# Will this change to a Trainium2 kernel pass its check?

The kernel runs 3 model parts in a row (t5enc, olmod, granited) on the 8 cores of one Trainium2 chip. It is written with Tile and Bass and kept as a source tree under src/, which a build step joins into one file. The check builds it, runs it in the instruction-level simulator with the race detector on, and compares the outputs with a reference. The source before the change passes.

## The change

~~~diff
--- a/src/schedule.py
+++ b/src/schedule.py
@@ -33,7 +33,7 @@
 OLMOD = """
     load_output load_gate_up:4 softmax t5enc.D:1,0,2 weights values:0,10 t5enc.Z0 t5enc.D:1,2,4 values:10,12
     load_gate_up:16 mix t5enc.part:1 t5enc.G:13,17 granited.allocate output t5enc.G:17,21 load_down:6 norm_y t5enc.G:21,22
-    residual t5enc.G:22,25 residual_rows t5enc.Z1 hidden granited.load_early down t5enc.D2
+    residual t5enc.Z1 t5enc.rows:0 t5enc.G:22,25 residual_rows hidden granited.load_early down t5enc.D2
     granited.load_gate_up:0,3 granited.vectors granited.constants granited.keys:0,0,1,2 settle sum t5enc.part:2
     granited.own_gains granited.open_x
 """
@@ -41,8 +41,8 @@
     load_gate_up:0,7 load:0 t5enc.D3 t5enc.part:3 keys:0,3 olmod.norm first_x rope
     olmod.result:0 project:0 olmod.result:1 x attend:0 t5enc.Z2 t5enc.D4 load_x out:0 t5enc.Z3 t5enc.D5 mlp:0
     load_gate_up:1,7 tables idle:10 down:0 load:1 next:1 keys:1,0,1,2,3 idle:4 project:1 heard t5enc.part:4 t5enc.part:5
-    attend:1 idle:16 out:1 t5enc.Z4 idle:16
-    mlp:1 t5enc.Z5 load_gate_up:2,7 tables idle:10 down:1 load:2 next:2 t5enc.rows keys:2,0,1,2,3 idle:4 project:2
+    attend:1 idle:16 out:1 t5enc.rows:1 t5enc.Z4 idle:16
+    mlp:1 t5enc.Z5 load_gate_up:2,7 tables idle:10 down:1 load:2 next:2 t5enc.rows:2 keys:2,0,1,2,3 idle:4 project:2
     attend:2 t5enc.W0 t5enc.W1 t5enc.W2 t5enc.W3 t5enc.W4 t5enc.W5 idle:9 out:2 idle:9 mlp:2 idle:9 down:2
 """
 def program(kit, t5, ol, gr):
@@ -67,9 +67,9 @@
         t5.ring, t5.down_ring, t5.sums_ring = (arena.banks(f"t5enc {n}") for n in ("ffn", "down", "sums"))
         run("t5enc", FEED_FORWARD)
     t5.ring, t5.down_ring = arena.banks("t5enc late"), arena.banks("t5enc last")
-    with ex.block(olmod.block(ol, plan.late_landings(t5), 2)):
+    with ex.block(olmod.block(ol, plan.late_landings(t5, slice(0, 1)), 3)):
         run("olmod", OLMOD)
-    with ex.block(granited.block(gr, plan.late_landings(t5), 4)):
+    with ex.block(granited.block(gr, plan.late_landings(t5, slice(1, 3)), 5)):
         run("granited", GRANITED)
         see_all(kit.tc, kit.nc.sync, kit.stream.log, ex.log)
         run("granited", "finish")
--- a/src/t5enc/down.py
+++ b/src/t5enc/down.py
@@ -38,11 +38,11 @@
         L.nc.vector.tensor_tensor(out if r == 7 else y, y if r else x, parts[:, r, :], ALU.add)
 def arrive_out(L):
     L.ex.arrive(("out", 0), [out_view(L)], hold=True)
-def send_rows(L):
-    dst = out_rank0(L)
-    L.ex.to_rank0(("out", 1), lambda r: dst[:, r, :], out_slots(L), acquire=[dst])
+def send_rows(L, k):
+    dst = out_rank0(L, k)
+    L.ex.to_rank0(("out", 1 + k), lambda r: dst[:, r, :], out_slots(L, k), acquire=[dst])
 def store_out(L, i):
     rows = L.out[i * P : (i + 1) * P, :].rearrange("p (r c) -> p r c", r=8)
-    src = out_rank0(L)[:, :, span(i, 1, DC)]
+    src = out_rank0(L, i // 2)[:, :, span(i % 2, 1, DC)]
     on_rank0(L.tc, ENG.SP, lambda: L.nc.sync.dma_start(out=rows, in_=src))
 
--- a/src/t5enc/plan.py
+++ b/src/t5enc/plan.py
@@ -19,7 +19,7 @@
 SCRATCH = PT_O + N_PT * T * 2
 def allocate(L):
     a = L.arena
-    L.all_rows = L.nc.dram_tensor("t5_rows", [P, NT * D], BF16)[:, :]
+    L.pairs = [L.nc.dram_tensor(f"t5_rows{k}", [P, 2 * D], BF16)[:, :] for k in range(NT // 2)]
     e, f = a.zone("e"), a.zone("f")
     L.land, L.scratch = e("land", [LAND // 2]), f("scratch", [SCRATCH // 2])
     L.at_k = e.next
@@ -75,8 +75,8 @@
     return Block([*free, *(t[:] for t in (*L.xy, *L.ssq))], 2 * NT + len(SSQ_GROUPS) + 4)
 def next_landing(L, n):
     return cut(L.ssq[0], 0, [n], F32)[0:N_CORES]
-def late_landings(L):
-    return [L.land[:, XYRAW_O // 2 : XYRAW_O // 2 + 16], L.all_rows]
+def late_landings(L, pairs):
+    return [L.land[:, XYRAW_O // 2 : XYRAW_O // 2 + 16], *L.pairs[pairs]]
 def mix_view(L, i):
     return cut(L.mix01, 4 * KIB * i, [8, 2 * P]) if i < 2 else cut(L.land, MIX_O + 4 * KIB * (i - 2), [8, 2 * P])
 def xy_view(L, i):
@@ -90,12 +90,12 @@
     return L.w_gu[n][:, half, k, (j - SLICES[n][0]) * P : (j + 1 - SLICES[n][0]) * P]
 def out_view(L):
     return L.xy[0][0:NEXT, :].rearrange("p (r c) -> p r c", r=8)
-def out_rank0(L):
-    return L.all_rows.rearrange("p (r c) -> p r c", r=8)
+def out_rank0(L, k):
+    return L.pairs[k].rearrange("p (r c) -> p r c", r=8)
 def out_slot(L, i):
     return cut(L.land, ROWS_O + i * DC * 2, [DC])
-def out_slots(L):
-    return cut(L.land, ROWS_O, [NT * DC])
+def out_slots(L, k):
+    return cut(L.land, ROWS_O + k * 2 * DC * 2, [2 * DC])
 def out_rows(L, n):
     return out_view(L)[0:n].rearrange("b r c -> b (r c)")
 def ssq_group(i):
--- a/src/t5enc/steps.py
+++ b/src/t5enc/steps.py
@@ -108,7 +108,7 @@
         "J": lambda i: down.residual(L, i),
         "Z": lambda i, *part: down.total(L, i, *part),
         "I": lambda i: down.arrive_out(L),
-        "rows": lambda: down.send_rows(L),
+        "rows": lambda k: down.send_rows(L, k),
         "W": lambda i: down.store_out(L, i),
     }
 def steps(L):
~~~

## Review

The diff splits one transfer to rank 0, keyed ("out", 1), into three keyed ("out", 1 + k), and raises the last numbers passed to olmod.block and granited.block from 2 to 3 and from 4 to 5. Where are to_rank0, arrive, Block and late_landings defined and used across src/, and what are the counts passed to them?

~~~text
$ grep -rnE 'to_rank0|def arrive|late_landings|Block\(|\.block\(|def block|class Block|all_rows|out_rank0|out_slots?\(|ROWS_O|on_rank0' src
src/olmod/plan.py:68:def block(L, others, n):
src/olmod/plan.py:69:    return Block([*L.landings, *others], 4 + n)
src/olmod/steps.py:7:def block(L, others, n):
src/olmod/steps.py:8:    return plan.block(L, others, n)
src/schedule.py:60:    with ex.block(plan.block(t5)):
src/schedule.py:70:    with ex.block(olmod.block(ol, plan.late_landings(t5), 2)):
src/schedule.py:72:    with ex.block(granited.block(gr, plan.late_landings(t5), 4)):
src/common/routes.py:10:def on_rank0(tc, engine, do):
src/common/layout.py:13:def blocks(ap, n, size=P):
src/common/exchange.py:10:class Block(NamedTuple):
src/common/exchange.py:19:    def block(self, b):
src/common/exchange.py:34:    def arrive(self, key, aps, hold=False):
src/common/exchange.py:53:    def to_rank0(self, key, place, src, acquire=()):
src/granited/steps.py:10:def block(L, others, n):
src/granited/steps.py:11:    return Block([*L.landings, *others], len(L.landings) + n)
src/t5enc/down.py:5:from src.common.routes import on_rank0
src/t5enc/down.py:7:from src.t5enc.plan import out_rank0, out_slot, out_slots, out_view, part_out, part_view
src/t5enc/down.py:28:    L.nc.scalar.copy(out_slot(L, i), bank[:, 0:DC])
src/t5enc/down.py:30:    add(L, i, slice(0, P), lo, hi, out_slot(L, i))
src/t5enc/down.py:36:    parts, x, y = part_view(L, i)[rows], out_slot(L, i)[rows], L.sum[rows]
src/t5enc/down.py:39:def arrive_out(L):
src/t5enc/down.py:42:    dst = out_rank0(L)
src/t5enc/down.py:43:    L.ex.to_rank0(("out", 1), lambda r: dst[:, r, :], out_slots(L), acquire=[dst])
src/t5enc/down.py:46:    src = out_rank0(L)[:, :, span(i, 1, DC)]
src/t5enc/down.py:47:    on_rank0(L.tc, ENG.SP, lambda: L.nc.sync.dma_start(out=rows, in_=src))
src/t5enc/plan.py:12:ROWS_O = 20 * KIB
src/t5enc/plan.py:13:SST_O = ROWS_O + NT * DC * 2
src/t5enc/plan.py:22:    L.all_rows = L.nc.dram_tensor("t5_rows", [P, NT * D], BF16)[:, :]
src/t5enc/plan.py:72:def block(L):
src/t5enc/plan.py:75:    return Block([*free, *(t[:] for t in (*L.xy, *L.ssq))], 2 * NT + len(SSQ_GROUPS) + 4)
src/t5enc/plan.py:78:def late_landings(L):
src/t5enc/plan.py:79:    return [L.land[:, XYRAW_O // 2 : XYRAW_O // 2 + 16], L.all_rows]
src/t5enc/plan.py:93:def out_rank0(L):
src/t5enc/plan.py:94:    return L.all_rows.rearrange("p (r c) -> p r c", r=8)
src/t5enc/plan.py:95:def out_slot(L, i):
src/t5enc/plan.py:96:    return cut(L.land, ROWS_O + i * DC * 2, [DC])
src/t5enc/plan.py:97:def out_slots(L):
src/t5enc/plan.py:98:    return cut(L.land, ROWS_O, [NT * DC])
src/t5enc/steps.py:58:    def arrive_mix(i, hold=False):
~~~

The grep put Block and its block context at src/common/exchange.py:10 and 19, arrive at 34 and to_rank0 at 53; late_landings has two callers, src/schedule.py:70 and 72. Hazards so far: a Block count that no longer matches the arrivals, an acquire outside the block holding its landing, and slots at ROWS_O sent before they are written. What do block, arrive and to_rank0 do with the landings, the count and acquire?

~~~text
$ cat -n src/common/exchange.py | sed -n '1,75p'
1	from contextlib import contextmanager
2	from typing import NamedTuple
3	from concourse import mybir
4	from src.common.base import ENG, GROUPS
5	from src.common.order import forget
6	from src.common.routes import per_core
7	SLOTS = "R p f -> S p R f"
8	ONE_ROW = "R p f -> S (R p) f"
9	SLICES = "R p (S f) -> S p R f"
10	class Block(NamedTuple):
11	    landings: list
12	    exchanges: int
13	class Exchange:
14	    def __init__(self, tc):
15	        self.tc, self.nc, self.cc = tc, tc.nc, None
16	        self.log = []
17	        self.sent = {}
18	    @contextmanager
19	    def block(self, b):
20	        with self.tc.collective(replica_groups=GROUPS, shared_outs=b.landings, sems=b.exchanges) as self.cc:
21	            self.sem, self.owed, self.sent = {}, {}, dict(self.sent)
22	            yield self
23	            assert len(self.sem) == b.exchanges
24	        self.cc = None
25	    def _sem(self, key):
26	        if key not in self.sem:
27	            self.sem[key] = self.cc.sems[len(self.sem)]
28	        return self.sem[key]
29	    def send(self, key, dst, src, pattern=SLOTS, how="repeat"):
30	        inc = self.cc.remote_dma_broadcast_einops(dst, src, remote_sem=self._sem(key), **{how: pattern})
31	        self.owed[key] = self.owed.get(key, 0) + inc
32	        self.sent.setdefault(key, []).append(self.cc.last_trigger)
33	        self.log.append(self.cc.last_trigger.ins.name)
34	    def arrive(self, key, aps, hold=False):
35	        mark = self.cc.wait_inc(self.sem[key], self.owed[key], acquire=aps, block_collective=hold)
36	        self.log.append(mark.ins.name)
37	        return mark
38	    def gather(self, key, dst, src, pattern=SLOTS):
39	        self.send(key, dst, src, pattern)
40	        self._arrive_alone(key, dst)
41	        return dst
42	    def gather_later(self, key, dst, src, pattern=SLOTS):
43	        self.send(key, dst, src, pattern)
44	        return lambda: self.forget_own_send(key, self.arrive(key, [dst], hold=True))
45	    def scatter(self, key, dst, src, pattern):
46	        self.send(key, dst, src, pattern, how="rearrange")
47	        self._arrive_alone(key, dst)
48	    def _arrive_alone(self, key, dst):
49	        self.nc.gpsimd.nop()
50	        self.forget_own_send(key, self.arrive(key, [dst]))
51	    def received(self, key):
52	        return lambda inst: self.forget_own_send(key, inst)
53	    def to_rank0(self, key, place, src, acquire=()):
54	        sem = self._sem(key)
55	        for rank, target, masks in per_core(self.tc, ENG.Pool):
56	            self.cc.remote_dma(
57	                place(rank), src, remote_sem=sem, pid=target.pnc, routing_id=target.rid, dma_engine_mask=masks[rank]
58	            )
59	            if rank == 0:
60	                self.cc.wait_inc(sem, sum(m.bit_count() for m in masks), acquire=list(acquire))
61	    def forget_own_send(self, key, inst):
62	        for trigger in self.sent[key]:
63	            forget(
64	                self.tc, inst, trigger, "the arrivals cover this core's own block",
65	                query=mybir.DependencyQuery.ANY_SYNC,
66	            )
67	    def settle(self, *sources):
68	        for t in sources:
69	            self.nc.gpsimd.memset(t[0:1, 0:1], 0.0)
~~~

exchange.py lines 20 to 28 and 53 to 60 answer that: landings become shared_outs, the count must equal the distinct keys used (assert at 23), and in to_rank0 rank 0 alone calls wait_inc, with acquire and without block_collective. Open: stale slots when rows:k sends, landing life, counts. From the hunk in src/schedule.py: which steps precede rows:0, rows:1 and rows:2 in each block, and where did Z1 stand?

~~~text
$ cat -n src/schedule.py | sed -n '1,80p'
1	from src.common.handover import keep_rows
2	from src.common.order import see_all
3	from src.common.script import Runner
4	from src.granited import steps as granited
5	from src.granited.config import B as GRANITED_ROWS
6	from src.olmod import steps as olmod
7	from src.olmod.config import B as OLMOD_ROWS
8	from src.t5enc import plan
9	from src.t5enc import steps as t5enc
10	START = """
11	    B6 T0 U0 B1 T1 U1 B1 K0 T2 R0 K1 E0 R1 U2 E1 T3 K2 R2 E2 U3 T4 K3 R3 U4 E3 T5 K4 R4 K5 E4 U5
12	    R5 E5 Q0 V0
13	"""
14	ATTENTION = """
15	    S0 Q2 S1 Q1 P0 V5 S2 V1 P1 V4 S3 V3 P2 S4 V2 P3 S5 A0 Q3 A1 N0 P4 M0 A2 P5 S6 Q4 S7 A3 N1
16	    Q5 P6 M1 S8 A4 Y0 P7 A5 S9 N2 O0 P8 A6 X0 S10 H1 A7 M2 N3 P9 S11 O1
17	"""
18	LAST_ATTENTION = """
19	    A8 M3 A9 N4 P10 Y3 P11 X1 M4 A10 A11 F00 N5 O2 O3 M5
20	"""
21	FIRST_HIDDEN = """
22	    F01 X2 F02 F03 X3 F04 O4 O5 X4 X5
23	"""
24	FEED_FORWARD = """
25	    sent load_down olmod.allocate olmod.load_qkv olmod.load_keys:12 olmod.rows
26	    L1 G:0,2 C:2,3 G:2,4 C:4,5 G:4,5 olmod.load_values:1 L2 L3 G:5,7 J0 D0 part:0,0 sent L4 L5 G:7,9 first_rows sent
27	    part:0,1 J1 olmod.masks G:9,11 olmod.keys:0 J2 G:11,13 olmod.load_values:5 olmod.keys:1 J3 I0 olmod.x
28	    olmod.turn_x olmod.keys:2 olmod.rotation olmod.queries olmod.keys:3 olmod.squares sent olmod.gain olmod.keys:4
29	    J4 olmod.keys:5 olmod.new_values olmod.load_values:10 olmod.no_tokens olmod.place_values J5 olmod.keys:6
30	    olmod.rotate olmod.tables olmod.keys:7,8 olmod.norm_qk olmod.keys:9 olmod.place_qk olmod.keys:10,11
31	    olmod.scores olmod.load_values:12 olmod.late
32	"""
33	OLMOD = """
34	    load_output load_gate_up:4 softmax t5enc.D:1,0,2 weights values:0,10 t5enc.Z0 t5enc.D:1,2,4 values:10,12
35	    load_gate_up:16 mix t5enc.part:1 t5enc.G:13,17 granited.allocate output t5enc.G:17,21 load_down:6 norm_y t5enc.G:21,22
36	    residual t5enc.G:22,25 residual_rows t5enc.Z1 hidden granited.load_early down t5enc.D2
37	    granited.load_gate_up:0,3 granited.vectors granited.constants granited.keys:0,0,1,2 settle sum t5enc.part:2
38	    granited.own_gains granited.open_x
39	"""
40	GRANITED = """
41	    load_gate_up:0,7 load:0 t5enc.D3 t5enc.part:3 keys:0,3 olmod.norm first_x rope
42	    olmod.result:0 project:0 olmod.result:1 x attend:0 t5enc.Z2 t5enc.D4 load_x out:0 t5enc.Z3 t5enc.D5 mlp:0
43	    load_gate_up:1,7 tables idle:10 down:0 load:1 next:1 keys:1,0,1,2,3 idle:4 project:1 heard t5enc.part:4 t5enc.part:5
44	    attend:1 idle:16 out:1 t5enc.Z4 idle:16
45	    mlp:1 t5enc.Z5 load_gate_up:2,7 tables idle:10 down:1 load:2 next:2 t5enc.rows keys:2,0,1,2,3 idle:4 project:2
46	    attend:2 t5enc.W0 t5enc.W1 t5enc.W2 t5enc.W3 t5enc.W4 t5enc.W5 idle:9 out:2 idle:9 mlp:2 idle:9 down:2
47	"""
48	def program(kit, t5, ol, gr):
49	    ex, arena = kit.ex, kit.arena
50	    run = Runner({
51	        "t5enc": t5enc.steps(t5),
52	        "olmod": olmod.steps(ol) | {"x": lambda: keep_rows(kit.nc, plan.out_rows(t5, OLMOD_ROWS), ol.xn[:])},
53	        "granited": granited.steps(gr) | {"x": lambda: granited.take_x(gr, ol.res[0:GRANITED_ROWS, :])},
54	    })
55	    t5enc.open_layer(t5)
56	    ol.ss_all, gr.before = plan.next_landing(t5, 2 * OLMOD_ROWS), ol
57	    olmod.open_layer(ol)
58	    run("t5enc", START)
59	    t5enc.late_constants(t5)
60	    with ex.block(plan.block(t5)):
61	        plan.attention_banks(t5)
62	        run("t5enc", ATTENTION)
63	        t5.ring = arena.banks("t5enc last attention")
64	        run("t5enc", LAST_ATTENTION)
65	        t5.ring = arena.banks("t5enc first hidden")
66	        run("t5enc", FIRST_HIDDEN)
67	        t5.ring, t5.down_ring, t5.sums_ring = (arena.banks(f"t5enc {n}") for n in ("ffn", "down", "sums"))
68	        run("t5enc", FEED_FORWARD)
69	    t5.ring, t5.down_ring = arena.banks("t5enc late"), arena.banks("t5enc last")
70	    with ex.block(olmod.block(ol, plan.late_landings(t5), 2)):
71	        run("olmod", OLMOD)
72	    with ex.block(granited.block(gr, plan.late_landings(t5), 4)):
73	        run("granited", GRANITED)
74	        see_all(kit.tc, kit.nc.sync, kit.stream.log, ex.log)
75	        run("granited", "finish")
~~~

Exchange lines 53 to 60 showed that the send reads src on Pool and that no wait on the slots is written there. From the hunk in src/t5enc/down.py: which step writes the slot of each row tile i, does it write in place in that slot, and what do total with a part and send_rows then read?

~~~text
$ cat -n src/t5enc/down.py | sed -n '1,48p'
1	from src.common.base import ALU, ENG, P
2	from src.common.evacuate import copier
3	from src.common.exchange import SLICES
4	from src.common.layout import span
5	from src.common.routes import on_rank0
6	from src.t5enc.config import D, DC, DVE_ONLY, N_HID, NEXT, NF
7	from src.t5enc.plan import out_rank0, out_slot, out_slots, out_view, part_out, part_view
8	WIDE = 512
9	def down(L, i, lo=0, hi=D // WIDE):
10	    for q in range(lo, hi):
11	        bank = (L.ring if i in DVE_ONLY else L.down_ring).bank()
12	        for j in range(NF):
13	            hid, w = L.hid[i % N_HID][:, span(j, 1)], L.w_d[:, j, span(q, 1, WIDE)]
14	            L.nc.tensor.matmul(bank[:], hid, w, start=j == 0, stop=j == NF - 1)
15	        out = part_out(L, i)[:, span(q, 1, WIDE // DC), :]
16	        copier(L.nc, 0 if i in DVE_ONLY else q + 1)(out, bank[:].rearrange("p (s c) -> p s c", c=DC))
17	def send(L, i, half=None):
18	    rows = {None: slice(0, P), 0: slice(0, NEXT), 1: slice(NEXT, P)}[half]
19	    src = part_out(L, i)[rows].rearrange("p s c -> p (s c)")
20	    L.ex.scatter(("part", i, half), part_view(L, i)[rows], src, SLICES)
21	def residual(L, i):
22	    bank = L.sums_ring.bank()
23	    for m in range(DC // P):
24	        L.nc.tensor.matmul(
25	            bank[:, span(m, 1)], L.xyraw[:, m, span(i, 1)], L.const.ident[:],
26	            start=m == 0, stop=m == 1, skip_group_check=True,
27	        )
28	    L.nc.scalar.copy(out_slot(L, i), bank[:, 0:DC])
29	def total(L, i, lo=0, hi=8):
30	    add(L, i, slice(0, P), lo, hi, out_slot(L, i))
31	def first_rows(L):
32	    rows = slice(0, NEXT)
33	    add(L, 0, rows, 0, 8, L.mine0[rows])
34	    L.ex.send(("out", 0), out_view(L), L.mine0[rows])
35	def add(L, i, rows, lo, hi, out):
36	    parts, x, y = part_view(L, i)[rows], out_slot(L, i)[rows], L.sum[rows]
37	    for r in range(lo, hi):
38	        L.nc.vector.tensor_tensor(out if r == 7 else y, y if r else x, parts[:, r, :], ALU.add)
39	def arrive_out(L):
40	    L.ex.arrive(("out", 0), [out_view(L)], hold=True)
41	def send_rows(L):
42	    dst = out_rank0(L)
43	    L.ex.to_rank0(("out", 1), lambda r: dst[:, r, :], out_slots(L), acquire=[dst])
44	def store_out(L, i):
45	    rows = L.out[i * P : (i + 1) * P, :].rearrange("p (r c) -> p r c", r=8)
46	    src = out_rank0(L)[:, :, span(i, 1, DC)]
47	    on_rank0(L.tc, ENG.SP, lambda: L.nc.sync.dma_start(out=rows, in_=src))
~~~

The earlier grep put ROWS_O, all_rows, out_slots and late_landings in src/t5enc/plan.py at lines 12, 22, 97 and 78. Where do the slots lie in land, which other tile or view of land overlaps bytes 20 KIB upward, and what does the block of t5enc list as landings with its count?

~~~text
$ cat -n src/t5enc/plan.py | sed -n '1,80p'
1	from src.common.arena import cut
2	from src.common.base import BF16, F32, KIB, N_CORES, P
3	from src.common.exchange import Block
4	from src.t5enc.config import (
5	    DC, DH, HEADS, KT_D, N_HID, N_PB, N_PT, N_SN, N_XY, NEXT, NF, NT, SLICES, SSQ_GROUPS, STRIP, T, D,
6	)
7	MIX_O = 0
8	PART_O = 0
9	SEND_O = 8 * KIB
10	XYRAW_O = 16 * KIB
11	SUM_O = 19 * KIB
12	ROWS_O = 20 * KIB
13	SST_O = ROWS_O + NT * DC * 2
14	LAND = 24 * KIB
15	SN_O = 0
16	PB_O = SN_O + N_SN * T * 4
17	PT_O = PB_O + N_PB * T * 2
18	JUNK_O = PT_O
19	SCRATCH = PT_O + N_PT * T * 2
20	def allocate(L):
21	    a = L.arena
22	    L.all_rows = L.nc.dram_tensor("t5_rows", [P, NT * D], BF16)[:, :]
23	    e, f = a.zone("e"), a.zone("f")
24	    L.land, L.scratch = e("land", [LAND // 2]), f("scratch", [SCRATCH // 2])
25	    L.at_k = e.next
26	    w_k, w_q, w_v = (e(name, [KT_D, DC]) for name in ("w_k", "w_q", "w_v"))
27	    L.w_qkv = [w_q, w_k, w_v]
28	    L.xt, L.xyraw = cut(L.land, 0, [KT_D, T]), cut(L.land, XYRAW_O, [2, T])
29	    L.junk = cut(L.scratch, JUNK_O, [D])
30	    x, xy = a.zone("b"), a.zone("b")
31	    L.x = [x(f"x{i}", [D]) for i in range(NT)]
32	    L.xy = [xy(f"xy{i}", [16 * P]) for i in range(NT)]
33	    weights, down = a.zone("d"), a.zone("c")
34	    L.w_gu = [weights(f"w_gu{lo}", [2, KT_D, (hi - lo) * P]) for lo, hi in SLICES]
35	    L.w_d = down("w_d", [NF, D])
36	    attention(L, a.zone("a"))
37	    strips, ffn = a.zone("g"), a.zone("g")
38	    L.bias = [strips(f"bias{h}", [STRIP]) for h in range(HEADS)]
39	    feed_forward(L, ffn, a.zone("h"))
40	def attention(L, z):
41	    L.w_o = z("w_o", [KT_D, DC])
42	    L.qt, L.kt = z("qt", [2, T]), z("kt", [2, T])
43	    L.rb = z("rb", [T], F32)
44	    L.xs, L.xres = z("xs", [NT, DC]), z("xres", [2, T])
45	    L.mixq = [z(f"mixq{n}", [DC]) for n in range(2)]
46	    L.mixt = [z(f"mixt{n}", [2 * P]) for n in range(2)]
47	    L.xyp = [z(f"xyp{n}", [2 * P]) for n in range(N_XY)]
48	    L.sq = [z(f"sq{n}", [2 * P]) for n in range(N_XY)]
49	    L.ssqcol = [z(f"ssqcol{n}", [32]) for n in range(2)]
50	    L.ssqrow = [z(f"ssqrow{n}", [32 * len(group)]) for n, group in enumerate(SSQ_GROUPS)]
51	    L.v = z("v", [NT, HEADS, DH + 1])
52	    L.flip = z("flip", [P])
53	    L.g_a, L.g_af, L.g_m = z("g_a", [KT_D]), z("g_af", [KT_D], F32), z("g_m", [2])
54	    L.ssx, L.rstd, L.split = z("ssx", [NT], F32), z("rstd", [NT], F32), z("split", [NT, 2])
55	    L.nmax = z("nmax", [2 * 2 * NT], F32)
56	    L.rinv = z("rinv", [NT, HEADS], F32)
57	    z.next = z.hi - 32
58	    L.mhalf = z("mhalf", [1], F32)
59	def feed_forward(L, z, sums):
60	    L.hid = [z(f"hid{n}", [NF * P]) for n in range(N_HID)]
61	    L.gu = [z(f"gu{n}", [2 * P]) for n in range(3)]
62	    L.gl = [z(f"gl{n}", [P]) for n in range(3)]
63	    L.rb2 = [z(f"rb2_{n}", [P], F32) for n in range(N_HID)]
64	    L.sst = cut(L.land, SST_O, [2, 8, 32])
65	    L.sum, L.mine0 = cut(L.land, SUM_O, [DC], F32), cut(L.land, SST_O, [DC])
66	    L.ssq = [sums(f"ssq_in{n}", [8 * 32 * len(group)]) for n, group in enumerate(SSQ_GROUPS)]
67	    L.ssq2, L.rstd2, L.split2 = sums("ssq2", [NT, 8], F32), sums("rstd2", [NT], F32), sums("split2", [NT, 2])
68	def attention_banks(L):
69	    a = L.arena
70	    L.pt_bank, (L.o_bank,), L.s = a.fixed("t5enc exps"), a.fixed("t5enc products"), a.fixed("t5enc scores", 1024)
71	    L.ring = a.banks("t5enc attention")
72	def block(L):
73	    L.mix01 = L.arena.tile("mix01", [P, 2 * 8 * 2 * P], BF16, L.at_k)
74	    free = [L.land[:, LAND // 2 - 16 :], L.mix01[:]]
75	    return Block([*free, *(t[:] for t in (*L.xy, *L.ssq))], 2 * NT + len(SSQ_GROUPS) + 4)
76	def next_landing(L, n):
77	    return cut(L.ssq[0], 0, [n], F32)[0:N_CORES]
78	def late_landings(L):
79	    return [L.land[:, XYRAW_O // 2 : XYRAW_O // 2 + 16], L.all_rows]
80	def mix_view(L, i):
~~~

schedule.py lines 34 to 45 answer it: Z0 and the moved Z1 precede rows:0, Z2 and Z3 precede rows:1, Z4 and Z5 precede rows:2; down.py line 38 writes slot i at r == 7. plan.py puts slots at 20 KIB, below SST_O. Counts of the late blocks are open. From olmod/plan.py:68 of the grep: what landings and exchanges does the olmod block hold, and what lies around it?

~~~text
$ cat -n src/olmod/plan.py | sed -n '10,85p'
10	SENDS, DIAG = 512, 2560
11	def places(L):
12	    L.v_dram = L.nc.dram_tensor("v_new_rows", [B, NL], BF16)
13	    a, b, d, e, f = (L.arena.zone(z) for z in "abdef")
14	    L.at_w, L.at_rows = a.slots(W, 3), a.next
15	    q, k, new = ([at, at + GROUP] for at in L.at_w)
16	    e.next = e.hi - 6 * GROUP
17	    land, out, last = (e.slots(GROUP, 2) for _ in range(3))
18	    b, d, f = b.slots(GROUP, 6), d.slots(GROUP, 10), f.slots(GROUP, 6)
19	    L.at_keys = [*last, *out, *land, *f]
20	    L.at_values = [b[1], *d[:4], *q, *k, b[0], *last]
21	    L.at_out, L.at_new, L.at_landing, L.at_exps = out[0], new, land, f[4]
22	    L.at_gate_up = [*f[:4], *d[:4], *last, *b[:2], *q, *k]
23	    L.at_down = [d[4], d[6], out[0], f[5], new[0]]
24	    L.at_x1n, L.at_sg, L.at_z = d[8], b[4], b[5]
25	    L.kc, L.vc, L.kt, L.wg, L.wu = [], [], {}, [], []
26	def early(L):
27	    z = L.arena.zone("a")
28	    z.next = L.at_rows
29	    L.xn = z("xn", [D], parts=B)
30	    L.at_vn = z.next
31	    L.row_b, L.row_g = z("row_b", [6, 128], parts=1), z("row_g", [2, NL], parts=1)
32	    L.at_b = z.next
33	    L.rot = z("rot", [128], F32)
34	    L.xt = z("xt", [DC, B])
35	    L.sq = z("sq", [2 * HL, B])
36	    L.ss_mine = z("ss_mine", [2 * B], F32, parts=1)
37	    L.at_qt = z.next
38	    L.qkg, L.qk_rot = z("qkg", [2 * HL, B], F32), z("qk_rot", [2 * HL, B], F32)
39	    masks(L, L.arena.zone("h", SENDS))
40	    L.tp, L.ps = L.arena.banks("olmod transposes"), L.arena.banks("olmod projections")
41	def new_tiles(L):
42	    a = L.arena.tile
43	    L.v_new = a("v_new", [128, NG, HD], BF16, L.at_new[0])
44	    L.kt_new = a("kt_new", [128, NG, GP, SG], BF16, L.at_new[1])
45	    L.r_qk = a("r_qk", [128, 2, B], F32, L.at_new[1] + bytes_of([NG, GP, SG], BF16))
46	def late(L):
47	    a = L.arena
48	    L.tp, L.ps = a.banks("olmod late transposes"), a.banks("olmod late")
49	    L.a_all, L.z_all = (a.tile(n, [B, N_CORES, NL], BF16, at) for n, at in zip(("a_all", "z_all"), L.at_landing))
50	    L.b_all = L.d_all = a.tile("b_all", [B, N_CORES, ROW], F32, L.at_b)
51	    L.landings = [t[:] for t in (L.a_all, L.b_all, L.z_all)]
52	    softmax(L)
53	    z = a.zone("a")
54	    z.next = L.at_new[1]
55	    L.mixt, L.ss_a = z("mixt", [HL, B]), z("ss_a", [1], F32, B)
56	    L.gains = z("gains", [2, NL], parts=B)
57	    L.junk = [z(f"junk{n}", [128], parts=B) for n in range(2)]
58	    at = z.next
59	    L.mt_all = z("mt_all", [DC, B])
60	    L.x1t = a.tile("x1t", [128, DC, B], BF16, at)
61	    sends = a.zone("h", SENDS)
62	    L.a_mine, L.b_mine, L.d_mine = (
63	        a.tile(n, [B, width], dtype, sends.take(-(-bytes_of([width], dtype) // ALIGN) * ALIGN))
64	        for n, width, dtype in (("a_mine", NL, BF16), ("b_mine", ROW, F32), ("d_mine", ROW, F32))
65	    )
66	    L.diag = a.tile("diag", [B, B], BF16, a.zones["h"][0] + DIAG)
67	    L.res = a.tile("res", [B, D], BF16, L.at_rows)
68	def block(L, others, n):
69	    return Block([*L.landings, *others], 4 + n)
70	def masks(L, z):
71	    L.mask_a = z("mask_a", [NT, GP])
72	    L.qm = z("qm", [NR, NT, 32])
73	    L.mask_b = z("mask_b", [5, GP, SG])
74	    L.perm_f, L.perm = z("perm_f", [NR, NT, GP], F32), z("perm", [NR, NT, GP])
75	    L.cols = z("cols", [8], F32)
76	    L.eps, L.r_a, L.ss_m = z("eps", [1], F32), z("r_a", [1], F32, B), z("ss_m", [1], F32, B)
77	def softmax(L):
78	    a = L.arena
79	    columns, z, over = a.zone("a"), a.zone("f"), a.zone("f")
80	    columns.next, z.next, over.next = L.at_vn + NL * 2, L.at_exps, L.at_exps
81	    L.mx, L.shift = columns("mx", [5], F32), columns("shift", [1], F32)
82	    L.sums = z("sums", [5], F32)
83	    L.e, L.et = z("e", [NJ1 * 128]), z("et", [NJ1, PAIRS])
84	    L.den, L.rden = z("den", [1], F32), z("rden", [PAIRS], F32)
85	    L.hid = [over(f"hid{k}", [HC], parts=B) for k in range(2)]
~~~

exchange.py line 23 makes every block use exactly its count of keys, so the list of keys decides the counts 3 and 5. Which calls to send, gather, gather_later, scatter, arrive and settle exist in src/, and which code names part_view?

~~~text
$ grep -rnE 'ex\.(send|gather|gather_later|scatter|arrive|received|settle|to_rank0)|landings|part_view|\.land\b|zone\("e"\)|zones?\b.*=|PART_O|SEND_O' src
src/olmod/down.py:36:    L.ex.scatter("z", L.z_all[:], L.z_mine[:], SLICES)
src/olmod/down.py:54:    L.ex.gather("d", L.d_all[:], L.d_mine[:])
src/olmod/attn.py:56:    L.ex.gather("a", L.a_all[:], L.a_mine[:])
src/olmod/rows.py:22:    L.ex.received(key)(L.nc.vector.tensor_reduce(sums, rows[:, :, NL // 2 :], AXXY, ALU.add))
src/olmod/plan.py:51:    L.landings = [t[:] for t in (L.a_all, L.b_all, L.z_all)]
src/olmod/plan.py:69:    return Block([*L.landings, *others], 4 + n)
src/olmod/steps.py:49:    L.ex.settle(L.a_mine, L.b_mine)
src/olmod/qkv.py:27:    L.ex.gather("ss", L.ss_all, L.ss_mine[:], ONE_ROW)
src/olmod/residual.py:17:        transposed(L.nc, out, chunks[here], eye, bank, half, L.ex.received("a"))
src/olmod/residual.py:23:    L.hear_b = L.ex.gather_later("b", L.b_all[:], L.b_mine[:])
src/olmod/residual.py:34:    L.ex.received("b")(L.nc.vector.tensor_copy(L.a_all[:], bf16_rows(L.b_all)))
src/olmod/residual.py:47:    L.ex.received("b")(plus(L.nc, L.x1n[:], bf16_rows(L.b_all), L.r_a[:], x))
src/schedule.py:70:    with ex.block(olmod.block(ol, plan.late_landings(t5), 2)):
src/schedule.py:72:    with ex.block(granited.block(gr, plan.late_landings(t5), 4)):
src/common/arena.py:7:        self.zones, at = {}, 0
src/common/arena.py:10:            self.zones[name] = (at, at + size)
src/common/arena.py:15:    def zone(self, name, skip=0):
src/common/exchange.py:11:    landings: list
src/common/exchange.py:20:        with self.tc.collective(replica_groups=GROUPS, shared_outs=b.landings, sems=b.exchanges) as self.cc:
src/granited/mlp.py:10:        accumulate(L.nc, y[:, B * t : B * t + B], pairs, each=L.ex.received(("mix", l)))
src/granited/mlp.py:18:    each = L.ex.received(("xm", l))
src/granited/mlp.py:28:    L.ex.gather(("hid", l), L.got["hid", l][:], ht[:])
src/granited/mlp.py:40:        accumulate(L.nc, y[:, B * t : B * t + B], pairs, each=L.ex.received(("hid", l)))
src/granited/attn.py:64:    L.ex.gather(("mix", l), L.got["mix", l][:], mt[:].rearrange("p t b -> p (t b)"))
src/granited/plan.py:13:    landings(L, f, last)
src/granited/plan.py:44:def landings(L, z, last):
src/granited/plan.py:54:    L.landings = [t[:] for t in L.got.values()]
src/granited/steps.py:11:    return Block([*L.landings, *others], len(L.landings) + n)
src/granited/steps.py:20:        qkv.project(L, l, L.got["xa", l], sums, L.ex.received(("xa", l)))
src/granited/steps.py:34:    L.ex.gather(("last", 0), got[:], L.osb[:].rearrange("b q t -> b (q t)"))
src/granited/residual.py:35:    L.ex.gather((kind, l), L.got[kind, l][:], pay[:])
src/granited/residual.py:46:    L.ex.gather((kind + "_ss", l), L.got[kind + "_ss", l][:], row[:], ONE_ROW)
src/granited/residual.py:53:    row_sums(L.nc, ss[:, 0:B], L.const.ones[0:8, :], blocks(rows, 2, B), L.ex.received((kind + "_ss", l)))
src/t5enc/down.py:7:from src.t5enc.plan import out_rank0, out_slot, out_slots, out_view, part_out, part_view
src/t5enc/down.py:20:    L.ex.scatter(("part", i, half), part_view(L, i)[rows], src, SLICES)
src/t5enc/down.py:34:    L.ex.send(("out", 0), out_view(L), L.mine0[rows])
src/t5enc/down.py:36:    parts, x, y = part_view(L, i)[rows], out_slot(L, i)[rows], L.sum[rows]
src/t5enc/down.py:40:    L.ex.arrive(("out", 0), [out_view(L)], hold=True)
src/t5enc/down.py:43:    L.ex.to_rank0(("out", 1), lambda r: dst[:, r, :], out_slots(L), acquire=[dst])
src/t5enc/plan.py:8:PART_O = 0
(61 lines in all)
~~~

exchange.py line 20 passes the landings to tc.collective, and to_rank0 relies on remote_dma and wait_inc there. A landing in DRAM that leaves its block, and a semaphore taken again by the next block, stay open. Where does the library define collective, remote_dma, wait_inc and the treatment of shared_outs and sems?

~~~text
$ grep -rnE 'def collective|def remote_dma|def wait_inc|shared_outs|block_collective|class .*Collective' lib/concourse
(library or docs, not printed)
~~~

The greps listed the keys: olmod has a, b, z and d plus part 1, part 2 and now out 1, so 4 + 3; granited has its landings plus part 3 to 5 and out 2 and 3, so 5. The count hazard is closed. The library grep pointed to tile.py:603 onward. What does it demand of a slot whose wait runs on one rank, and what orders its release?

~~~text
$ cat -n lib/concourse/tile.py | sed -n '603,682p'
(library or docs, not printed)
~~~

tile.py 603 to 681 showed that a collective's ready signal waits, by value, until the announced arrivals are in on three sets of slots: its own, those of the previous collective that shares its token, and on trn2 some of earlier ones that wait_inc has named since; settled slots are excepted. src/common/exchange.py 59 to 60 announces out 1 on rank 0 alone, and the grep shows to_rank0 called at down.py:43 alone, formerly in the last block. How does wait_inc, at tile.py:727 of the grep, count announcements made in one core's arm?

~~~text
$ cat -n lib/concourse/tile.py | sed -n '683,762p'
(library or docs, not printed)
~~~

tile.py 756 to 760 answers: the arms of a core switch may differ in what they announce on one slot, and the join brings the smaller totals up to the largest, so rank 0 alone announcing is allowed. Open: does one slot more per block, drawn from the ring at exchange.py:27, still fit; is per_core a core switch; does part_view keep Z1 and its parts apart?

~~~text
$ grep -rnE 'collective_sem|n_sems|sems=|TileContext|SwitchCoreId|def per_core|yield|def part_view|def part_out|PART_O|SEND_O|SSQ_GROUPS =|\bNT\b.* = |^NT|L\.got|got\[|LAYERS|def forget|hear_b|"part"|stream=|entry=' src
src/olmod/config.py:22:NT = 4
src/olmod/steps.py:31:    L.hear_b()
src/olmod/loads.py:55:        yield t, src, PIECE
src/olmod/loads.py:62:        yield t, columns[:, :, q, :], None
src/olmod/residual.py:23:    L.hear_b = L.ex.gather_later("b", L.b_all[:], L.b_mine[:])
src/common/order.py:3:def forget(tc, inst, target, reason, **kw):
src/common/routes.py:4:def per_core(tc, engine):
src/common/routes.py:5:    for arm in tc.SwitchCoreId([engine], n=ARMS):
src/common/routes.py:9:        yield rank, PhysicalAddress.from_phys(cores[0], node_id=arm.node_id_4), masks
src/common/routes.py:11:    for arm in tc.SwitchCoreId([engine], n=ARMS):
src/common/exchange.py:20:        with self.tc.collective(replica_groups=GROUPS, shared_outs=b.landings, sems=b.exchanges) as self.cc:
src/common/exchange.py:22:            yield self
src/common/exchange.py:61:    def forget_own_send(self, key, inst):
src/granited/config.py:2:LAYERS = 3
src/granited/mlp.py:7:    y, wo, mix = L.ps.bank("yo"), L.w[l, "o"], L.got["mix", l]
src/granited/mlp.py:13:    nc, xa, gu = L.nc, L.got["xm", l], L.ps.bank("gu")
src/granited/mlp.py:28:    L.ex.gather(("hid", l), L.got["hid", l][:], ht[:])
src/granited/mlp.py:31:    y, hid = L.ps.bank("yd"), L.got["hid", l]
src/granited/attn.py:64:    L.ex.gather(("mix", l), L.got["mix", l][:], mt[:].rearrange("p t b -> p (t b)"))
src/granited/plan.py:3:from src.granited.config import B, D, E, KTW, LAYERS, OWN
src/granited/plan.py:36:    L.gains, L.half_gains = z("gains", [2, LAYERS, 2]), z("half_gains", [2, LAYERS, 2], F32)
src/granited/plan.py:45:    L.got = {}
src/granited/plan.py:46:    for l in range(LAYERS):
src/granited/plan.py:50:            L.got[kind, l] = z(f"{kind}{l}", shape)
src/granited/plan.py:51:    for kind, l in [key for key in L.got if key[0][0] == "x"]:
src/granited/plan.py:52:        L.got[kind + "_ss", l] = L.arena.tile(f"{kind}{l}_ss", [8, 2 * B], BF16, z.take(256))
src/granited/plan.py:53:    L.got["last", 0] = L.arena.tile("in_last", [B, 8, OWN], BF16, last)
src/granited/plan.py:54:    L.landings = [t[:] for t in L.got.values()]
src/granited/plan.py:60:    L.p, L.part = z("p", [KTW]), z("part", [P], F32, E)
src/granited/steps.py:20:        qkv.project(L, l, L.got["xa", l], sums, L.ex.received(("xa", l)))
src/granited/steps.py:33:    got = L.got["last", 0]
src/granited/steps.py:34:    L.ex.gather(("last", 0), got[:], L.osb[:].rearrange("b q t -> b (q t)"))
src/granited/steps.py:35:    store_rows([L.nc.scalar], L.out, got[:].rearrange("b r n -> b (r n)"))
src/granited/loads.py:6:from src.granited.config import HOLDS, LANES, LAYERS, O_BEHIND, OWN, PIECE
src/granited/loads.py:21:        yield f"k{n}", L.k_ring, (1, 2048), [(slice(0, 1), k[:, n : n + 1])]
src/granited/loads.py:22:    yield "kv", L.kv_ring, (2, 8, 128), [(0, rows["w_k"]), (1, rows["w_v"])]
src/granited/loads.py:23:    yield "q", L.q_ring, (8, 512), quarters(8, rows["w_q"])
src/granited/loads.py:24:    yield "v", L.v_ring, (16, 256), quarters(16, v)
src/granited/loads.py:27:            yield "o", L.o_ring, (16, 256), quarters(16, by_tile(ins["w_o"][l]))
src/granited/loads.py:29:        yield f"gu{n}", L.gu_ring, (2, 1, 1024), [(m, rows[w][:, n : n + 1]) for m, w in sides]
(57 lines in all)
~~~

routes.py 5 and 11 show per_core and on_rank0 as core switches; the printed lines did not show part_view's body, which stays open. Granited/plan.py 45 to 54 gives a landing per key for three layers, so its block is the larger. The count is that of the Block (exchange.py:20); the slots come from the ring named at tile.py:604. How many slots has that ring, and what does collective refuse?

~~~text
$ grep -rnE 'COLLECTIVE_[A-Z_]*SEM[A-Z_]* *=|num_collective_sem|collective_sem[a-z_]*(: int|=[0-9]| = [0-9])|collective_ring|ring slots|len\(self\._?collective_sem|sems (>|<=) |collective_semaphores?\(' lib/concourse
(library or docs, not printed)
~~~

The grep found a default of 8 collective semaphores at tile.py:1478 and a cap compared at tile.py:2042, but not the number this kernel sets, so whether one more slot fits stays open. The part_view body also stays open. Does the changed kernel pass its check when run?

## Verdict

1. The change splits t5_rows and its single send into three pairs: rows:0 in the olmod block, rows:1 and rows:2 in the granited block; Z1 moves ahead of rows:0.
2. Unwritten slots: down.py 29 to 38 writes slot i in total. Z0 and Z1 precede rows:0, Z2 and Z3 rows:1, Z4 and Z5 rows:2 (schedule.py 34 to 45). Z1 still follows part:1 at line 35. Closed.
3. Offsets: slot i starts at ROWS_O + i * DC * 2 (plan.py 96); pair k starts at ROWS_O + k * 2 * DC * 2, the slot 2k. store_out reads pair i // 2, column block i % 2. Closed.
4. Counts: exchange.py 23 requires exact use. Olmod adds part 1, part 2 and out 1 to 4; granited adds part 3, 4, 5 and out 2, 3 to its landings. 3 and 5 match. Closed.
5. Landings: pair 0 is declared in olmod, pairs 1 and 2 in granited, where each is sent.
6. Deadlock or semaphore race: rank 0 alone announces. tile.py 756 to 760 allows totals that differ between the arms of a core switch, and by tile.py 611 to 615 a ready signal waits until the arrivals announced on the slots it takes are in, settled slots excepted; without block_collective Pool does not execute the marker of a slot (tile.py 745 to 747). Closed on those lines.
7. Open: the size of the semaphore ring against one more slot per block, and the body of part_view. Both weigh little: the moved Z1 makes its reads, and its writes of L.sum and slot 1, earlier, and a refusal over the ring is less likely. The change likely passes.

Forecast: passes.

## The check

~~~text
tile_stack_t5enc_olmod_granited.py: 50 modules, 2309 lines
Relative error of output 0 in the simulator: 4.475e-03
Relative error of output 1 in the simulator: 6.726e-03
Relative error of output 2 in the simulator: 7.566e-03
1 passed
~~~

## What the pass rests on

The result answers yes: the changed kernel passed with relative errors 4.475e-03, 6.726e-03 and 7.566e-03; the ring and part_view were not shown. Slots 0 and 1 are read by rows:0, and down.py 28 puts the bare residual there before total replaces it. Does the pass rest on Z1 standing ahead of rows:0 in src/schedule.py?

The order of Z1 ahead of rows:0 in OLMOD makes the send of pair 0 read slot 1 after total has replaced it. Slot 1 already holds the residual copied by J1 (down.py 28, schedule.py 27), so the read is of written memory of the same tile. With the two steps swapped, Tile should order the write of Z1 behind the send instead of ahead of it. Rank 0 should then store row tile 1 without the eight summed parts, with no race and no deadlock: wrong values in one output.

~~~diff
--- a/src/schedule.py
+++ b/src/schedule.py
@@ -33,7 +33,7 @@
 OLMOD = """
     load_output load_gate_up:4 softmax t5enc.D:1,0,2 weights values:0,10 t5enc.Z0 t5enc.D:1,2,4 values:10,12
     load_gate_up:16 mix t5enc.part:1 t5enc.G:13,17 granited.allocate output t5enc.G:17,21 load_down:6 norm_y t5enc.G:21,22
-    residual t5enc.Z1 t5enc.rows:0 t5enc.G:22,25 residual_rows hidden granited.load_early down t5enc.D2
+    residual t5enc.rows:0 t5enc.Z1 t5enc.G:22,25 residual_rows hidden granited.load_early down t5enc.D2
     granited.load_gate_up:0,3 granited.vectors granited.constants granited.keys:0,0,1,2 settle sum t5enc.part:2
     granited.own_gains granited.open_x
 """
~~~

Wrong values: the build and the run should finish without a race, the t5enc output, likely output 0, should exceed its tolerance because row tile 1 lacks the down-projection sum, and outputs 1 and 2 should keep 6.726e-03 and 7.566e-03.

~~~text
tile_stack_t5enc_olmod_granited.py: 50 modules, 2309 lines
Relative error of output 0 in the simulator: 2.156e-01
Relative error of output 1 in the simulator: 6.726e-03
Relative error of output 2 in the simulator: 7.566e-03
E   AssertionError: relative error 2.156472e-01 > 2e-2 in output 0
E   assert 0.2156472072316722 < 0.02
1 failed
~~~

## Why

In src/t5enc/down.py the send of pair k reads slots 2k and 2k+1 of L.land. residual first copies the bare residual into a slot; total replaces it at r == 7. In the changed src/schedule.py each rows:k stands after the Z steps of its two slots, and the check passed. With only Z1 moved behind rows:0, the check printed no race or deadlock, but the error of output 0 rose from 4.475e-03 to 2.156e-01 while outputs 1 and 2 kept theirs. That isolates the order of Z1 and rows:0; the orders for pairs 1 and 2, the numbers 3 and 5 and the landings of each block were not isolated. In these runs the outputs held with each rows send behind the totals of its slots, and output 0 was wrong with one send ahead of a total.

Read before the verdict: src/common/exchange.py:1-75, src/schedule.py:1-80, src/t5enc/down.py:1-48, src/t5enc/plan.py:1-80, src/olmod/plan.py:10-85, lib/concourse/tile.py:603-682, lib/concourse/tile.py:683-762.
